# Will this change to a Trainium2 kernel pass its check?

The kernel runs 3 model parts in a row (gemma1b, dsv2, olmo1) on the 8 cores of one Trainium2 chip. It is written with Tile and Bass and kept as a source tree under src/, which a build step joins into one file. The check builds it, runs it in the instruction-level simulator with the race detector on, and compares the outputs with a reference. The source before the change passes.

## The change

~~~diff
--- a/src/common/stream.py
+++ b/src/common/stream.py
@@ -5,15 +5,13 @@
     def __init__(self, k, depth=16):
         self.k, self.depth, self.count = k, depth, 0
         self.ring = [k.tc.alloc_semaphore(f"stream{i}") for i in range(depth)]
-        self.total = [0] * depth
     def load(self, out, in_, after=(), run=None):
         sp = self.k.sp
         sp.wait(after)
-        slot, self.count = self.count % self.depth, self.count + 1
-        sp.wait(Mark(self.ring[slot], self.total[slot]))
-        split = run and len(out.shape) == 3
-        for o, i in [(out[:, t, :], in_[:, t, :]) for t in range(out.shape[1])] if split else [(out, in_)]:
-            sp.eng.dma_start(out=o, in_=i, **({"max_dma_last_dim": run} if run else {})).then_inc(self.ring[slot], 16)
-            self.total[slot] += 16
-        return Mark(self.ring[slot], self.total[slot])
+        turn, slot = divmod(self.count, self.depth)
+        self.count += 1
+        if turn:
+            sp.wait(Mark(self.ring[slot], 16 * turn))
+        sp.eng.dma_start(out=out, in_=in_, **({"max_dma_last_dim": run} if run else {})).then_inc(self.ring[slot], 16)
+        return Mark(self.ring[slot], 16 * (turn + 1))
 
--- a/src/dsv2/attend.py
+++ b/src/dsv2/attend.py
@@ -10,7 +10,6 @@
     t = mm(k, s[:, keys - 128 : keys], k.c["ident"], k.c["tri"], False, True, mark=True)
     k.m["d_scores", g, h] = (s, t, sb[f"d_prob{g}"][:, h, :], sb[f"d_probn{g}"][:, h, :])
 def softmax(k, g, banks):
-    k.act.wait(k.m["y", 2].read if g else None)
     done, reads = row_softmax(k, f"d{g}", [k.m["d_scores", g, 0], k.m["d_scores", g, 1]], SCALE)
     for h in (0, 1):
         k.m["d_prob", g, h], k.banks.free[banks[h]] = done[h], reads[h]
@@ -27,7 +26,7 @@
     for b in range(g + 1):
         t = mm(k, out, sb["d_v"][:, b, 128 * h : 128 * h + 128], sb[f"d_probT{g}"][:, h, 128 * b : 128 * b + 128], b == 0, b == g, mark=b == g)
     k.act.wait(t, k.m["d_mix", 0].read if g else None)
-    e = k.banks.free[bank] = act_copy(k, sb["d_mix_src"][:, h, :], out)
-    if h:
-        k.m["d_mix", g] = k.exchange.gather(sb[f"d_mix{g}"][:], sb["d_mix_src"][:], "R p h t -> S p R h t", after=[e, k.m["y0b", 2] if g else None])
+    k.m["d_mix_src", g] = k.banks.free[bank] = act_copy(k, sb["d_mix_src"][:, h, :], out)
+def send(k, g, after=()):
+    k.m["d_mix", g] = k.exchange.gather(k.sb[f"d_mix{g}"][:], k.sb["d_mix_src"][:], "R p h t -> S p R h t", after=[k.m["d_mix_src", g], *after])
 
--- a/src/dsv2/fold.py
+++ b/src/dsv2/fold.py
@@ -1,15 +1,16 @@
 from src.common.kit import ACT, ALU, BF
 from src.common.ops import activate, copy, stt, ts, turn
 def _pairs(out, src, temp):
-    if out.shape[1] == 192:
+    if out.shape[1] == 576:
         return [(out, src, temp)]
     by_head = lambda a: a.rearrange("p (h c) -> p h c", h=2)
     return [(by_head(out[:, 0:256]), by_head(src)[:, :, 0:128], by_head(temp)[:, :, 0:128]),
             (by_head(out[:, 256:384]), by_head(src)[:, :, 128:192], by_head(temp)[:, :, 128:192])]
 def fold_tile(k, what, j):
-    sb, dve, g, room = k.sb, k.dve, k.g["d_a"], ("fold", "fold2")[j % 2]
-    dest, raw, n = sb[f"d_{what}"], sb[f"d_{what}_raw"], {"wkv": 192, "wq": 384}[what]
-    temp, ready = sb[room][:, 0:n], [k.m.get(f"d_{what}_raw"), k.m.get(("loaded", f"d_{what}_raw")), k.m["gains"]]
+    sb, dve, g, room = k.sb, k.dve, k.g["d_a"], {"wkv": ("fold_kv0", "fold_kv1"), "wq": ("fold", "fold2")}[what][j % 2]
+    dest, raw, n = sb[f"d_{what}"], sb[f"d_{what}_raw"], {"wkv": 576, "wq": 384}[what]
+    loaded = [k.m["d_wkv_raw", i] for i in (j, j + 9) if i < 16] if what == "wkv" else k.m["loaded", "d_wq_raw"]
+    temp, ready = sb[room][:, 0:n], [loaded, k.m["gains"]]
     dve.wait(ready)
     if j < 7:
         k.act.wait(ready, k.m.get(("folded", room)))
@@ -19,7 +20,7 @@
             a = stt(dve, out, src, g[:, j : j + 1], t, ALU.mult, ALU.add)
         else:
             a = ts(dve, out, src, g[:, j : j + 1], ALU.mult)
-    k.m["folded"] = k.m["folded", room] = k.m[f"d_{what}"] = a
+    k.m["folded", what] = k.m["folded", room] = k.m[f"d_{what}"] = a
 def fold_lift(k, j):
     k.act.wait(k.m["loaded", "d_lift"], k.m["gains"])
     k.m["d_lift"] = activate(k, k.sb["d_lift"][:, j, :], k.sb["d_lift"][:, j, :], ACT.Copy, scale=k.g["d_c"][:, j : j + 1])
--- a/src/dsv2/inputs.py
+++ b/src/dsv2/inputs.py
@@ -1,4 +1,3 @@
-import concourse.bass as bass
 from src.common.consts import Batch
 from src.common.kit import BF
 from src.common.stream import tiles
@@ -8,17 +7,19 @@
     for name in ("cos", "sin"):
         batch.load(k.sb.tiny(f"d_{name}", [128, 2, 32], BF)[:], k.ins[f"dsv2_{name}"].rearrange("(i p) c -> p i c", p=128))
     k.m["dsv2_small"] = batch.mark()
+KV_PARTS = ((0, 4), (9, 13), (4, 9), (13, 16))
 def load_kv(k, after=()):
-    kv, raw = tiles(k.ins["dsv2_w_kv"], 0, 16), k.sb["d_wkv_raw"]
-    k.m["d_wkv_raw"] = [k.stream.load(raw[:, :, 0:128], kv[:, :, bass.ds((k.sp_pid // 2) * 128, 128)], after),
-                        k.stream.load(raw[:, :, 128:192], kv[:, :, 512:576])]
+    for k0, k1 in KV_PARTS:
+        e = k.stream.load(k.sb["d_wkv_raw"][:, k0:k1, :], tiles(k.ins["dsv2_w_kv"], k0, k1), after)
+        for j in range(k0, k1):
+            k.m["d_wkv_raw", j] = e
 def load_tiles(k, name, k0, k1, after=()):
     out = {"w_q": "d_wq_raw", "w_lift": "d_lift", "w_o": "d_wo"}[name]
-    k.m.setdefault(("loaded", out), []).append(k.stream.load(k.sb[out][:, k0:k1, :], tiles(k.ins[f"dsv2_{name}"], k0, k1), after, run=512))
+    k.m.setdefault(("loaded", out), []).append(k.stream.load(k.sb[out][:, k0:k1, :], tiles(k.ins[f"dsv2_{name}"], k0, k1), after))
 def load_up(k, name, k0, after=()):
     k1 = k0 + 4
     out = k.sb[f"d_{name}"][:, FF * k0 : FF * k1].rearrange("p (k c) -> p k c", c=FF)
-    k.m.setdefault(f"d_{name}", []).append(k.stream.load(out, tiles(k.ins[f"dsv2_w_{name}"], k0, k1), after, run=684))
+    k.m.setdefault(f"d_{name}", []).append(k.stream.load(out, tiles(k.ins[f"dsv2_w_{name}"], k0, k1), after))
 def pad(k, after):
     k.pool.wait(after)
     for name in ("d_gate", "d_up"):
@@ -31,5 +32,5 @@
     for j in hidden:
         rows = 128 if j < 5 else HIDDEN[5][1]
         src = k.ins["dsv2_w_down"][128 * j : 128 * j + rows, :]
-        k.m.setdefault("d_down", []).append(k.stream.load(k.sb["d_down"][0:rows, j, :], src, [after, k.m["folded"], k.m["d_down zeros"]], run=512))
+        k.m.setdefault("d_down", []).append(k.stream.load(k.sb["d_down"][0:rows, j, :], src, [after, k.m["folded", "wq"], k.m["latents", 1], k.m["d_down zeros"]], run=1024))
 
--- a/src/dsv2/lift.py
+++ b/src/dsv2/lift.py
@@ -2,13 +2,13 @@
 from src.common.norms import column_sums
 from src.common.ops import activate, mm, rsqrt, tt
 def _latents(k, g, j):
-    return k.sb[f"kvT{g}"][:, 128 * j : 128 * j + 128]
+    return k.sb[f"kvT{g}"][:, j, :]
 def latent_squares(k, g):
     k.m["lat_sq", g] = []
     for j in range(4):
         out, x = k.sb[f"lat_sq{g}"][:, j, :], _latents(k, g, j)
         lane = (k.act, k.dve)[j % 2]
-        lane.wait(k.m["kvT", g])
+        lane.wait(k.m["kvT", g][j])
         k.m["lat_sq", g].append(tt(lane, out, x, x, ALU.mult) if j % 2 else activate(k, out, x, ACT.Square))
 def keys(k, g, h, bank):
     w = k.sb["d_lift"][:].rearrange("p k (h c) -> p k h c", h=2)
--- a/src/dsv2/plan.py
+++ b/src/dsv2/plan.py
@@ -2,26 +2,28 @@
 from src.dsv2.config import FF, GROUPS, PAD
 def place(k):
     row = k.sb.row
-    row("C", 0, ("d_wq", [128, 9, 384], BF), ("d_wkv", [128, 9, 192], BF), ("d_lift", [128, 4, 512], BF), ("d_wo", [128, 16, 256], BF),
-        ("d_down", [128, 6, 2048], BF))
-    at = row("C", 24704, ("d_wq_raw", [128, 16, 384], BF), ("d_wkv_raw", [128, 16, 192], BF))
-    assert at <= k.sb.at["d_down"] + 5 * 4096
+    row("C", 0, ("d_wq", [128, 9, 384], BF), ("d_lift", [128, 4, 512], BF), ("d_wo", [128, 16, 256], BF), ("d_wkv", [128, 9, 576], BF))
+    row("C", 22656, ("d_down", [128, 6, 2048], BF))
+    at = row("C", 29568, ("d_wq_raw", [128, 16, 384], BF))
+    assert k.sb.at["d_wkv"] + 9 * 576 * 2 <= 29568 and at <= k.sb.at["d_down"] + 5 * 4096
+    row("A", 0, ("d_wkv_raw", [128, 16, 576], BF))
     row("A", 0, ("d_gate", [128, 16 * FF + PAD], BF), ("d_up", [128, 16 * FF + PAD], BF))
     at = row("D", 43712, *((f"yr{h}", [128, 8, 11, 16], BF) for h in (0, 1)),
-             *((f"kv_src{h}", [128, 64], BF) for h in (0, 1)), *((f"k_raw{h}", [128, 128], BF) for h in (0, 1)),
-             ("qn", [128, 2, 256], BF), ("q_raw", [128, 256], BF), ("q_rot", [128, 256], BF))
-    assert at <= 52416
-    at = row("D", 52416, *((f"kvT{h}", [128, 512], BF) for h in (0, 1)), ("d_t1", [128, 128], F32),
+             *((f"kvT{h}", [128, 4, 128], BF) for h in (0, 1)), *((f"k_raw{h}", [128, 128], BF) for h in (0, 1)))
+    at = row("D", at + 256, ("qn", [128, 2, 256], BF), ("q_raw", [128, 256], BF), ("q_rot", [128, 256], BF), ("d_t1", [128, 128], F32),
         ("d_t2", [128, 128], F32), ("d_cosT", [128, 256], BF), ("d_sinT", [128, 256], BF), ("d_mix_src", [128, 2, 128], BF),
         ("k_rot", [128, 256], BF), ("kn", [128, 2, 256], BF), ("fold", [128, 384], F32))
-    assert k.sb.at["fold"] == 58560 and at <= 60096
-    row("D", k.sb.at["k_rot"], ("fold2", [128, 384], F32))
+    assert k.sb.at["fold"] == 58304 and at <= 60096
+    row("D", 56768, ("fold2", [128, 384], F32))
+    for i, place_ in enumerate((0, 8704)):
+        row("D", place_, (f"fold_kv{i}", [128, 576], F32))
     row("D", 60096, ("x2", [128, 2, 256], F32))
     row("D", 0, ("lat_sq0", [128, 4, 128], BF), ("lat_r0", [128, 128], F32), ("d_prob0", [128, 2, 128], F32), ("d_probn0", [128, 2, 128], BF),
         ("d_probT0", [128, 2, 128], BF), ("d_v", [128, 2, 256], BF), ("d_mix0", [128, 8, 2, 128], BF))
     row("D", 8704, ("lat_sq1", [128, 4, 128], BF), ("lat_r1", [128, 128], F32), ("d_probn1", [128, 2, 256], BF), ("d_probT1", [128, 2, 256], BF))
     row("D", 13312, ("d_mix1", [128, 8, 2, 128], BF))
-    row("D", 17408, ("xg1", [128, 8, 258], BF), ("d_prob1", [128, 2, 256], F32))
+    row("D", 17408, ("xg1", [128, 8, 258], BF))
+    row("D", 0, ("d_prob1", [128, 2, 256], F32))
     row("D", 27136, ("xg0", [128, 8, 258], BF), ("xg_src", [128, 2, 258], BF))
     row("D", 12288, ("x2_sq", [128, 2, 256], BF))
     row("D", 0, ("r2", [128, 256], F32), ("d_a", [128, 6, 128], BF))
--- a/src/dsv2/project.py
+++ b/src/dsv2/project.py
@@ -1,4 +1,3 @@
-import concourse.bass as bass
 from src.common.kit import ALU, F32
 from src.common.ops import mm, tt
 from src.dsv2.config import YT
@@ -6,19 +5,22 @@
     return k.sb[f"yr{g}"][:, :, 0:9, :]
 def r_of(k, g):
     return k.sb[f"yr{g}"].bitcast(F32)[:].rearrange("p r a b -> p r (a b)")[:, :, 72:88]
-def latents(k, g, bank):
-    sb, out, y = k.sb, k.banks.acc(bank, 128, 192), y_of(k, g)
-    k.pe.wait(k.m["yr", g], k.m["d_wkv"], k.banks.free[bank])
-    for kt in range(YT):
-        mm(k, out[:, 0:64], sb["d_wkv"][:, kt, 0:128], y[:, bass.ds(k.pe_parity * 4, 4), kt, :], kt == 0, kt == YT - 1)
-    for kt in range(YT):
-        t = mm(k, out[:, 64:192], sb["d_wkv"][:, kt, 64:192], y[:, :, kt, :], kt == 0, kt == YT - 1, mark=kt == YT - 1)
-    k.dve.wait(t, k.m["yr", g])
-    quarter = lambda a: a.rearrange("p (a b) -> p a b", a=4)
-    e = tt(k.dve, quarter(sb[f"kv_src{g}"][:]), quarter(out[:, 0:64]), r_of(k, g)[:, bass.ds(k.dve_pid % 2 * 4, 4), :], ALU.mult)
-    k.m["kvT", g] = k.exchange.gather(sb[f"kvT{g}"][:].rearrange("p (r t) -> p r t", r=8), sb[f"kv_src{g}"][:], "R p t -> S p R t", after=[e])
-    every = lambda a: a.rearrange("p (a b) -> p a b", a=8)
-    k.m["k_raw", g] = k.banks.free[bank] = tt(k.dve, every(sb[f"k_raw{g}"][64:128, :]), every(out[64:128, 64:192]), r_of(k, g)[64:128], ALU.mult)
+def latents(k, g, banks):
+    sb, y, every = k.sb, y_of(k, g), lambda a: a.rearrange("p (a b) -> p a b", a=8)
+    k.m["kvT", g] = []
+    for j in range(5):
+        bank = banks[j % 2]
+        out, first = k.banks.acc(bank, 128, 128), 128 * j if j < 4 else 448
+        k.pe.wait(k.m["yr", g], k.m["d_wkv"], k.banks.free[bank])
+        for kt in range(YT):
+            t = mm(k, out, sb["d_wkv"][:, kt, first : first + 128], y[:, :, kt, :], kt == 0, kt == YT - 1, mark=kt == YT - 1)
+        k.dve.wait(t, k.m["yr", g])
+        if j < 4:
+            e = k.banks.free[bank] = tt(k.dve, every(sb[f"kvT{g}"][:, j, :]), every(out), r_of(k, g), ALU.mult)
+            k.m["kvT", g].append(e)
+        else:
+            k.m["k_raw", g] = k.banks.free[bank] = tt(k.dve, every(sb[f"k_raw{g}"][64:128, :]), every(out[64:128, :]), r_of(k, g)[64:128], ALU.mult)
+    k.m["latents", g] = t
 def _cols(g):
     return slice(128 * g, 128 * g + 128)
 def query_tile(k, g, part, bank):
--- a/src/gemma1b/inputs.py
+++ b/src/gemma1b/inputs.py
@@ -42,9 +42,9 @@
 def load_down(k, k0, k1, after=()):
     down, n, full = k.ins["gemma1b_w_down"], HIDDEN[-1][1], min(k1, 6)
     if k0 < full:
-        k.m.setdefault("w_down", []).append(k.stream.load(k.sb["w_down"][:, k0:full, :], tiles(down, k0, full), after, run=576))
+        k.m.setdefault("w_down", []).append(k.stream.load(k.sb["w_down"][:, k0:full, :], tiles(down, k0, full), after))
     if k1 == 7:
-        k.m.setdefault("w_down", []).append(k.stream.load(k.sb["w_down"][0:n, 6, :], down[768:864, :], after, run=576))
+        k.m.setdefault("w_down", []).append(k.stream.load(k.sb["w_down"][0:n, 6, :], down[768:864, :], after))
 def pad(k):
     for name in ("w_gate", "w_up"):
         k.m["pad"] = k.pool.done(k.nc.gpsimd.memset(k.sb[name][:, KT * FF : KT * FF + PAD], 0.0))
--- a/src/gemma1b/mlp.py
+++ b/src/gemma1b/mlp.py
@@ -1,8 +1,8 @@
 from src.common.kit import ACT, ALU
 from src.common.ops import act_copy, activate, copy, mm, tt
 from src.gemma1b.config import EACH, FF, HIDDEN, KT
-def up_tile(k, g, j, banks, slot):
-    sb, pe, (h0, size) = k.sb, k.pe, HIDDEN[j]
+def up_tile(k, g, j, banks):
+    sb, pe, (h0, size), slot = k.sb, k.pe, HIDDEN[j], j % 2
     for w, bank in zip(("w_gate", "w_up"), banks):
         pe.wait(k.m["hT", g], k.m[w, int(j > 3)], k.m["pad"], k.banks.free[bank])
         for kt in range(KT):
--- a/src/gemma1b/plan.py
+++ b/src/gemma1b/plan.py
@@ -24,7 +24,7 @@
     for g in range(GROUPS):
         row("D", BLOCK * g + 4096, (f"y_src{g}", [128, 8, KT, EACH], BF), (f"y_dst{g}", [128, 8, KT, EACH], BF))
     row("D", BLOCK * 2, ("hT2", [128, 8, KT, EACH], BF), ("hid2", [128, 7, 128], BF), ("gate2", [128, 7, 128], BF))
-    at = row("D", 43712, *(x for g in (0, 1) for x in ((f"hT{g}", [128, 8, KT, EACH], BF), (f"hid{g}", [128, 7, 128], BF))),
+    at = row("D", 43712, *((f"hT{g}", [128, 8, KT, EACH], BF) for g in (0, 1)), *((f"hid{g}", [128, 7, 128], BF) for g in (0, 1)),
              ("act1", [128, 2, 128], BF))
-    assert at <= 52416
+    assert at <= 58304
 
--- a/src/phases/dsv2.py
+++ b/src/phases/dsv2.py
@@ -2,80 +2,79 @@
 from src.gemma1b import finish
 from src.gemma1b import mlp as g_mlp
 from src.phases.mlp import gemma1b_down, late, late_gelu
-def queries(k, g, banks, rot_bank):
+def queries(k, g, banks):
     for part, bank in zip((2, 0, 1), banks):
         project.query_tile(k, g, part, bank)
-    project.rotate_queries(k, g, rot_bank)
+    project.rotate_queries(k, g, banks[0])
 def lift_half(k, g, banks):
     a, b, c, d = banks
     lift.latent_squares(k, g)
+    lift.latent_scales(k, g, c)
     lift.keys(k, g, 0, a)
     lift.keys(k, g, 1, b)
-    lift.latent_scales(k, g, c)
-    lift.values(k, g, d)
     lift.scale_keys(k, g, 0, a)
     lift.scale_keys(k, g, 1, b)
+    lift.values(k, g, d)
 def stream_for_mlp(k, part):
     if part == 0:
-        inputs.load_up(k, "gate", 0, [k.m["x1", 2], k.m["y_attn", 1]])
+        inputs.load_up(k, "gate", 0, [k.m["y", 0].ready, k.m["x1", 2], k.m["y_attn", 1], k.m["folded", "wkv"]])
         inputs.load_up(k, "gate", 4, k.m["y", 1].ready)
-        inputs.load_up(k, "gate", 8)
+        inputs.load_up(k, "gate", 8, k.m["yr", 1].ready)
+        inputs.load_up(k, "gate", 12)
+        inputs.load_tiles(k, "w_o", 0, 16)
+        inputs.load_up(k, "up", 0)
     elif part == 1:
-        inputs.load_up(k, "gate", 12, k.m["kvT", 0].ready)
-        inputs.load_tiles(k, "w_o", 0, 8)
-        inputs.load_tiles(k, "w_o", 8, 16)
-        for name, k0 in (("up", 0), ("up", 4), ("up", 8), ("up", 12)):
-            inputs.load_up(k, name, k0)
+        inputs.load_up(k, "up", 4, k.m["d_mix", 0].ready)
+        inputs.load_up(k, "up", 8)
+        inputs.load_up(k, "up", 12)
     else:
-        inputs.load_down(k, range(6), k.m["d_mix", 0].ready)
+        inputs.load_down(k, range(6), k.m["xg", 0])
 def first_half(k):
-    project.latents(k, 0, 4)
-    stream_for_mlp(k, 1)
-    late(k, 3)
-    finish.start(k, 1, 7)
+    project.latents(k, 0, (4, 5))
+    project.query_tile(k, 0, 2, 6)
     project.rotate_keys(k, 0, 5)
-    queries(k, 0, (4, 5, 4), 5)
-    finish.end(k, 1, 6)
-    late(k, 4)
-    finish.send(k, 1, 7)
-    late(k, 5)
-    late(k, 6)
-    lift_half(k, 0, (4, 5, 2, 3))
+    lift_half(k, 0, (4, 7, 2, 3))
+    project.rotate_queries(k, 0, 6)
+    project.query_tile(k, 0, 0, 0)
+    project.query_tile(k, 0, 1, 1)
     attend.scores(k, 0, 0, 6)
     attend.scores(k, 0, 1, 7)
     attend.softmax(k, 0, (6, 7))
-    project.latents(k, 1, 0)
-    project.rotate_keys(k, 1, 1)
-    queries(k, 1, (5, 0, 1), 5)
+    project.latents(k, 1, (4, 5))
     attend.turn_probs(k, 0, 0, 2)
     attend.turn_probs(k, 0, 1, 3)
     attend.mix(k, 0, 0, 6)
     attend.mix(k, 0, 1, 7)
-    stream_for_mlp(k, 2)
+    attend.send(k, 0)
+def second_half(k):
+    project.query_tile(k, 1, 2, 0)
+    project.rotate_keys(k, 1, 1)
+    lift_half(k, 1, (4, 5, 2, 3))
+    project.rotate_queries(k, 1, 0)
+    project.query_tile(k, 1, 0, 1)
+    project.query_tile(k, 1, 1, 6)
+    late(k, 4)
+    out.w_o(k, 0, 7)
+    out.residual(k, 0, 7)
+    late(k, 5)
+    out.send(k, 0, 6)
+    mlp.zero_rows(k)
+    late(k, 6)
+    finish.spread_rows(k, 0)
+    attend.scores(k, 1, 0, 4)
+    attend.scores(k, 1, 1, 5)
     late_gelu(k)
     g_mlp.late_product(k, 2)
-    finish.spread_rows(k, 0)
-def second_half(k):
-    gemma1b_down(k, 2, (0, 1, 2))
-    lift_half(k, 1, (4, 5, 0, 1))
-    out.w_o(k, 0, 3)
-    out.residual(k, 0, 3)
-    attend.scores(k, 1, 0, 4)
-    attend.scores(k, 1, 1, 5)
-    out.send(k, 0, 2)
-    mlp.zero_rows(k)
+    attend.softmax(k, 1, (4, 5))
+    gemma1b_down(k, 2)
     finish.spread_rows(k, 1)
-    attend.softmax(k, 1, (4, 5))
-    finish.turn_all_rows(k, 0, (0, 1))
-    finish.start(k, 2, 6)
-    finish.end(k, 2, 7)
-    attend.turn_probs(k, 1, 0, 2)
+    attend.turn_probs(k, 1, 0, 4)
     attend.turn_probs(k, 1, 1, 3)
-    attend.mix(k, 1, 0, 0)
-    attend.mix(k, 1, 1, 1)
+    finish.turn_all_rows(k, 0, (6, 7))
 def dsv2_attention(k):
     stream_for_mlp(k, 0)
     first_half(k)
+    stream_for_mlp(k, 1)
     second_half(k)
-    finish.turn_all_rows(k, 1, (2, 3))
+    stream_for_mlp(k, 2)
 
--- a/src/phases/last.py
+++ b/src/phases/last.py
@@ -1,5 +1,5 @@
 from src.common import act_tables
-from src.common.warm import warm
+from src.dsv2 import attend as attend_d
 from src.dsv2 import mlp, out, rows
 from src.gemma1b import finish
 from src.olmo1 import attend, inputs, project
@@ -11,12 +11,17 @@
     def down(g, *quads, banks=(0, 1, 2, 3)):
         for n in quads:
             mlp.down(k, g, n // 2, n % 2, banks[n], n % 2 == 1)
-    act_tables.use(k, "silu")
     out.start_scales(k, 0)
-    warm(k, 5, 5)
-    out.end_scales(k, 0, 5)
+    attend_d.mix(k, 1, 0, 4)
+    attend_d.mix(k, 1, 1, 5)
+    finish.turn_all_rows(k, 1, (2, 3))
+    out.end_scales(k, 0, 6)
     for j in range(6):
         up(0, j)
+    finish.start(k, 2, 6)
+    finish.end(k, 2, 7)
+    attend_d.send(k, 1, [k.m["y0b", 2]])
+    act_tables.use(k, "silu")
     mlp.silu(k, 0)
     mlp.product(k, 0)
     up(1, 0)
@@ -26,7 +31,7 @@
     project.prepare(k)
     out.send(k, 1, 4)
     k.m["kT free"] = [k.m["up done", 2], k.m["rows", "y0_0"], k.m["rows", "y0_1"]]
-    inputs.load_keys(k, 0, k.m["query", 1, 1])
+    inputs.load_keys(k, 0, [k.m["query", 1, 1], k.m["kn", 1, 1], k.m["d_v", 1]])
     for i in range(3):
         inputs.load_projection(k, i, k.m["down 1", 2])
     inputs.load_keys(k, 1, [k.m["kn", 1, 1], k.m["d_v", 1], k.m["d_out", 1]])
--- a/src/phases/mlp.py
+++ b/src/phases/mlp.py
@@ -9,51 +9,59 @@
     inputs.load_down(k, 3, 7)
     d_inputs.load_kv(k)
     d_inputs.load_tiles(k, "w_lift", 0, 4)
-def gemma1b_down(k, g, banks):
+    d_inputs.load_tiles(k, "w_q", 0, 16, [k.m["head scale", "q", 1], k.m["xo"]])
+def gemma1b_down(k, g, banks=(0, 1, 2)):
     for c in range(3):
         mlp.down_part(k, g, c, banks[c], c == 1)
+def beside_up(k, n):
+    return {
+        0: [lambda: attend.turn_probs(k, 1, 4), lambda: attend.mix(k, 1, 5)],
+        1: [lambda: out.partial(k, 1, ((6, 0, 5, False), (7, 5, 4, True)))],
+        2: [lambda: fold.turn_tables(k, 4)],
+        9: [lambda: out.late_residual(k, 0, 4, 5)],
+        11: [lambda: out.late_residual(k, 1, 4, 5)],
+        12: [lambda: out.late_residual(k, 2, 4, 5)],
+        13: [lambda: out.late_residual(k, 3, 4, 5)],
+    }.get(n, []) + {
+        11: [lambda: fold.fold_tile(k, "wkv", 0), lambda: fold.fold_tile(k, "wkv", 1)],
+        12: [lambda: fold.fold_tile(k, "wkv", 2)],
+        13: [lambda: fold.fold_tile(k, "wkv", 3)],
+    }.get(n, [])
 def late(k, j):
     mlp.late_tile(k, 2, j, UP[j % 2])
 def gemma1b_mlp(k):
-    turns = iter(range(14))
-    def up(g, j):
-        n = next(turns) % 2
-        mlp.up_tile(k, g, j, UP[n], n)
-    up(0, 0)
-    attend.turn_probs(k, 1, 4)
-    attend.mix(k, 1, 5)
-    up(0, 1)
-    out.partial(k, 1, ((6, 0, 5, False), (7, 5, 4, True)))
-    up(0, 2)
-    fold.turn_tables(k, 4)
-    for j in (3, 4, 5, 6):
-        up(0, j)
-    up(1, 0)
-    up(1, 1)
-    gemma1b_down(k, 0, (4, 5, 6))
-    d_inputs.load_tiles(k, "w_q", 0, 16, [k.m["head scale", "q", 1], k.m["xo"], k.m["y", 0].ready])
-    for step in range(4):
-        up(1, 2 + step)
-        out.late_residual(k, step, 4, 5)
-        for j in (2 * step, 2 * step + 1):
-            fold.fold_tile(k, "wkv", j)
-    up(1, 6)
+    for n, (g, j) in enumerate([(g, j) for js in (range(4), range(4, 7)) for g in (0, 1) for j in js]):
+        mlp.up_tile(k, g, j, UP[j % 2])
+        for step in beside_up(k, n):
+            step()
     act_tables.use(k, "exp")
     d_inputs.pad(k, [k.m["x1", 2], k.m["y_attn", 1]])
+    for n, bank in enumerate((4, 5, 6, 7, 4, 5)):
+        mlp.down_part(k, n // 3, n % 3, bank, n % 3 == 1)
+        if n < 4:
+            fold.fold_tile(k, "wkv", n + 4)
+            fold.fold_lift(k, n)
+        if n == 3:
+            fold.fold_tile(k, "wkv", 8)
+        if n > 2:
+            fold.fold_tile(k, "wq", n - 3)
+    d_inputs.zero_down(k)
+    late(k, 0)
     finish.start(k, 0, 7)
-    mlp.down_part(k, 1, 0, 4, False)
-    finish.end(k, 0, 5)
-    fold.fold_tile(k, "wkv", 8)
-    mlp.down_part(k, 1, 1, 6, True)
-    finish.send(k, 0, 7)
-    mlp.down_part(k, 1, 2, 4, False)
-    d_inputs.zero_down(k)
-    for j in range(4):
-        fold.fold_lift(k, j)
-    for j in range(3):
-        late(k, j)
-        for i in range(3 * j, 3 * j + 3):
-            fold.fold_tile(k, "wq", i)
+    fold.fold_tile(k, "wq", 3)
+    finish.end(k, 0, 4)
+    late(k, 1)
+    finish.send(k, 0, 5)
+    fold.fold_tile(k, "wq", 4)
+    late(k, 2)
+    finish.start(k, 1, 6)
+    fold.fold_tile(k, "wq", 5)
+    finish.end(k, 1, 7)
+    fold.fold_tile(k, "wq", 6)
+    late(k, 3)
+    finish.send(k, 1, 4)
+    for j in (7, 8):
+        fold.fold_tile(k, "wq", j)
 def late_gelu(k):
     act_tables.use(k, "gelu")
     mlp.late_gelu(k, 2)
~~~

## Review

The diff moves the gather of d_mix into attend.send and drops the gather of kvT. The order of exchanges and their semaphores may change. Where is exchange.gather defined, and which calls over the whole of src/ use the exchange?

~~~text
$ grep -rnE 'exchange|def gather|def swap|def send' src
src/olmo1/project.py:13:def send(k):
src/olmo1/project.py:14:    k.m["y1T"] = k.exchange.gather(k.sb["y1T"][:], k.sb["y1b"][:, :, 0:48], "R p m t -> S p R m t", after=[k.m["y1b", 0, 1]])
src/olmo1/attend.py:59:        k.m["o_mix"] = k.exchange.gather(sb["o_mix"][:].rearrange("p r h b -> p r (h b)"), sb["o_q"][:], "R p f -> S p R f", after=[a])
src/olmo1/out.py:19:    k.m["rows", "y2"] = k.exchange.gather(k.rows["y2"][:, :, :], tok[:], "R p c -> S p R c", after=[a])
src/gemma1b/mlp.py:59:        k.m["y", g] = k.exchange.scatter(sb[f"y_dst{g}"][:], sb[f"y_src{g}"][:], "R p S k t -> S p R k t", after=[k.m["y part", g, i] for i in range(3)])
src/gemma1b/finish.py:21:def send(k, g, bank):
src/gemma1b/finish.py:27:    k.m["yr", g] = k.exchange.gather(sb[f"yr{g}"].bitcast(I32)[:].rearrange("p r a b -> p r (a b)"), src.bitcast(I32)[:].rearrange("p a b -> p (a b)"),
src/gemma1b/finish.py:56:def send_rows(k):
src/gemma1b/finish.py:57:    k.m["rows", "y0_2"] = k.exchange.gather(k.rows["y0_2"][:, :, :], k.y0_own[:, :], after=[k.m["y0 read"]])
src/gemma1b/out.py:23:    k.m["w parts", a] = k.exchange.scatter(flat("w_dst"), flat("w_src"), "R p S f -> S p R f", after=parts)
src/gemma1b/out.py:79:def send(k, g, after=()):
src/gemma1b/out.py:80:    k.m["hT", g] = k.exchange.gather(k.sb[f"hT{g}"][:], k.sb[f"h_src{g}"][:], "R p k t -> S p R k t", after=[k.m["h", g], *after])
src/phases/last.py:87:    k.pool.wait(k.exchange.all_read)
src/phases/attention.py:24:    k.exchange.prime()
src/schedule.py:11:    k.pool.wait(k.exchange.all_read)
src/common/kit.py:4:from src.common.exchange import Exchange
src/common/kit.py:26:        self.exchange = Exchange(self)
src/common/exchange.py:25:    def gather(self, out, in_, word=None, after=()):
src/dsv2/mlp.py:52:        k.m["d_y", g, i] = k.exchange.scatter(dst[:, :, i, :], src[:, :, i, :], "R p S t -> S p R t", after=[k.m["d_y part", g, i, b] for b in (0, 1)])
src/dsv2/mlp.py:55:        k.m["d_y", g, 0] = k.m["d_y", g, 1] = k.exchange.scatter(dst[:], src[:], "R p S i t -> S p R i t", after=parts)
src/dsv2/project.py:19:    k.m["kvT", g] = k.exchange.gather(sb[f"kvT{g}"][:].rearrange("p (r t) -> p r t", r=8), sb[f"kv_src{g}"][:], "R p t -> S p R t", after=[e])
src/dsv2/rows.py:10:    k.m["rows", name] = k.exchange.gather(k.rows[name][:, :, :], sb["y1_tok"][:, tile, at], "R p c -> S p R c", after=[e])
src/dsv2/attend.py:32:        k.m["d_mix", g] = k.exchange.gather(sb[f"d_mix{g}"][:], sb["d_mix_src"][:], "R p h t -> S p R h t", after=[e, k.m["y0b", 2] if g else None])
src/dsv2/out.py:27:def send(k, g, bank):
src/dsv2/out.py:35:    k.m["xg", g] = k.exchange.gather(sb[f"xg{g}"].bitcast(I32)[:], sb["xg_src"].bitcast(I32)[:, g, :], "R p c -> S p R c", after=[a, k.m["xg_src", g], *before])
~~~

The grep showed the class in src/common/exchange.py, gather at its line 25, and users in olmo1, gemma1b and dsv2. How does the exchange bind its semaphores and readers to the count of exchanges, and does the order or the parity of the sends matter?

~~~text
$ cat -n src/common/exchange.py | sed -n '1,75p'
1	from concourse import mybir
2	from src.common.lanes import Mark
3	F32 = mybir.dt.float32
4	class Exchange:
5	    def __init__(self, k):
6	        self.k, self.sends = k, 0
7	        self.all_read = []
8	    def _send(self, after, out, in_, **word):
9	        pool = self.k.pool
10	        pool.wait(after)
11	        n, self.sends = self.sends, self.sends + 1
12	        arrived, read = self.k.tc.alloc_semaphore(f"arrived{n}"), self.k.tc.alloc_semaphore(f"read{n}")
13	        trigger = pool.eng.remote_dma_broadcast_einops(out, in_, remote_sem=arrived, local_sem=read, **word)
14	        mark = Mark(arrived, trigger.ins.remote_sem_inc())
15	        mark.read = Mark(read, pool.eng.remote_dma_broadcast_local_sem_inc)
16	        mark.ready = after
17	        self.all_read.append(mark.read)
18	        return mark
19	    def prime(self):
20	        sb = self.k.sb
21	        if "prime_src" not in sb.tensors:
22	            self.k.m["prime_src"] = self.k.pool.done(self.k.nc.gpsimd.memset(sb.tiny("prime_src", [128, 2], F32)[:], 0.0))
23	        landing = sb.tiny(f"prime{self.sends}", [128, 8, 2], F32)
24	        self.all_read.append(self.gather(landing[:], sb["prime_src"][:], "R p c -> S p R c", after=[self.k.m["prime_src"]]))
25	    def gather(self, out, in_, word=None, after=()):
26	        return self._send(after, out, in_, repeat=word or "R p f -> S R p f")
27	    def scatter(self, out, in_, word, after=()):
28	        return self._send(after, out, in_, rearrange=word)
~~~

The exchange gives each send its own arrived and read semaphores, so no count is shared; no receiver is asked before a remote write. Landings rest on the marks that each sender waits for. Which tiles of src/gemma1b/plan.py share row D with fold_kv0 at 0, fold_kv1 at 8704, yr and kvT at 43712, and row A with d_wkv_raw at 0?

~~~text
$ cat -n src/gemma1b/plan.py | sed -n '1,32p'
1	from src.common.kit import BF, F32
2	from src.gemma1b.config import EACH, FF, GROUPS, KT, OWN, PAD
3	BLOCK = 8704
4	def place(k):
5	    row = k.sb.row
6	    row("A", 0, ("x_tok", [128, 3, 1152], BF), ("xT", [128, 9, 384], BF), ("w_k", [128, 9, 256], BF), ("w_v", [128, 9, 256], BF),
7	        ("w_q", [128, 9, 256], BF), ("w_o", [128, 2, 1152], BF),
8	        *((f"w_{way}{a}", [128, 8, 9, 16 - 8 * a], BF) for way in ("src", "dst") for a in (0, 1)))
9	    row("B", 0, ("w_gate", [128, KT * FF + PAD], BF), ("w_up", [128, KT * FF + PAD], BF), ("w_down", [128, 7, 1152], BF))
10	    row("B", 0, *((f"y0_side{g}", [128, KT, 128], BF) for g in (0, 1)), *((f"y0_rows{g}", [128, 1152], BF) for g in (0, 1)))
11	    row("C", 22656, ("junk", [128, 3, 1152], BF), ("x48", [48, 1152], BF))
12	    at = row("D", 0, ("mask", [128, 2, 384], BF), ("cos", [128, 3, 128], BF), ("sin", [128, 3, 128], BF), ("head_gains", [1, 512], BF),
13	             ("ck", [128, 3, 256], F32), ("sk", [128, 3, 256], F32), ("cq", [128, 2, 256], F32), ("sq", [128, 2, 256], F32),
14	             ("kT", [128, 2, 384], BF), ("qT", [128, 2, 192], BF), ("v", [128, 3, 256], BF), ("t1", [128, 2, 256], F32),
15	             ("t2", [128, 2, 256], F32), ("kr", [128, 2, 256], BF), ("prob", [128, 2, 384], F32), ("probn", [128, 2, 384], BF),
16	             ("probT", [128, 3, 192], BF))
17	    at = row("D", at, ("mixT", [128, 2, 192], BF), ("cos_q", [128, 2, 128], BF), ("sin_q", [128, 2, 128], BF))
18	    assert at <= 32768
19	    at = row("D", 32768, ("xo", [128, KT, OWN], BF), ("x1", [128, KT, OWN], F32), ("nsq", [128, KT, OWN], BF), ("yg", [128, KT, OWN], F32))
20	    for g in range(GROUPS):
21	        at = row("D", at, (f"h_src{g}", [128, KT, EACH], BF), (f"yr_src{g}", [128, KT + 2, EACH], BF))
22	    at = row("D", at, ("y0_tok", [16, 1152], BF))
23	    assert at <= 43712
24	    for g in range(GROUPS):
25	        row("D", BLOCK * g + 4096, (f"y_src{g}", [128, 8, KT, EACH], BF), (f"y_dst{g}", [128, 8, KT, EACH], BF))
26	    row("D", BLOCK * 2, ("hT2", [128, 8, KT, EACH], BF), ("hid2", [128, 7, 128], BF), ("gate2", [128, 7, 128], BF))
27	    at = row("D", 43712, *(x for g in (0, 1) for x in ((f"hT{g}", [128, 8, KT, EACH], BF), (f"hid{g}", [128, 7, 128], BF))),
28	             ("act1", [128, 2, 128], BF))
29	    assert at <= 52416
~~~

Row A holds x_tok at 0 to 6912, xT to 13824 and w_k to 18432, the very bytes of the new d_wkv_raw. In row C, junk and x48 lie at 22656 to 31872. The load of d_wkv_raw names no wait. The diff edits the loader in src/phases/mlp.py: what waits stand ahead of it on the queue?

~~~text
$ cat -n src/phases/mlp.py | sed -n '1,70p'
1	from src.common import act_tables
2	from src.dsv2 import fold
3	from src.dsv2 import inputs as d_inputs
4	from src.gemma1b import attend, finish, inputs, mlp, out
5	UP = ((0, 2), (1, 3))
6	def stream_for_dsv2(k):
7	    inputs.load_up(k, "w_up", 1, 0, 9, k.m["hT", 0])
8	    inputs.load_down(k, 0, 3)
9	    inputs.load_down(k, 3, 7)
10	    d_inputs.load_kv(k)
11	    d_inputs.load_tiles(k, "w_lift", 0, 4)
12	def gemma1b_down(k, g, banks):
13	    for c in range(3):
14	        mlp.down_part(k, g, c, banks[c], c == 1)
15	def late(k, j):
16	    mlp.late_tile(k, 2, j, UP[j % 2])
17	def gemma1b_mlp(k):
18	    turns = iter(range(14))
19	    def up(g, j):
20	        n = next(turns) % 2
21	        mlp.up_tile(k, g, j, UP[n], n)
22	    up(0, 0)
23	    attend.turn_probs(k, 1, 4)
24	    attend.mix(k, 1, 5)
25	    up(0, 1)
26	    out.partial(k, 1, ((6, 0, 5, False), (7, 5, 4, True)))
27	    up(0, 2)
28	    fold.turn_tables(k, 4)
29	    for j in (3, 4, 5, 6):
30	        up(0, j)
31	    up(1, 0)
32	    up(1, 1)
33	    gemma1b_down(k, 0, (4, 5, 6))
34	    d_inputs.load_tiles(k, "w_q", 0, 16, [k.m["head scale", "q", 1], k.m["xo"], k.m["y", 0].ready])
35	    for step in range(4):
36	        up(1, 2 + step)
37	        out.late_residual(k, step, 4, 5)
38	        for j in (2 * step, 2 * step + 1):
39	            fold.fold_tile(k, "wkv", j)
40	    up(1, 6)
41	    act_tables.use(k, "exp")
42	    d_inputs.pad(k, [k.m["x1", 2], k.m["y_attn", 1]])
43	    finish.start(k, 0, 7)
44	    mlp.down_part(k, 1, 0, 4, False)
45	    finish.end(k, 0, 5)
46	    fold.fold_tile(k, "wkv", 8)
47	    mlp.down_part(k, 1, 1, 6, True)
48	    finish.send(k, 0, 7)
49	    mlp.down_part(k, 1, 2, 4, False)
50	    d_inputs.zero_down(k)
51	    for j in range(4):
52	        fold.fold_lift(k, j)
53	    for j in range(3):
54	        late(k, j)
55	        for i in range(3 * j, 3 * j + 3):
56	            fold.fold_tile(k, "wq", i)
57	def late_gelu(k):
58	    act_tables.use(k, "gelu")
59	    mlp.late_gelu(k, 2)
60	    act_tables.use(k, "exp")
~~~

Ahead of load_kv, line 7 passes the wait for hT 0, and lines 8 and 9 pass none. The exchange grep printed src/phases/attention.py as the caller of prime. Does that phase call the loader of src/phases/mlp.py, and at what point among the reads of x_tok, xT and w_k?

~~~text
$ cat -n src/phases/attention.py | sed -n '1,80p'
1	from src.common import act_tables, consts
2	from src.common.warm import warm
3	from src.dsv2 import fold
4	from src.dsv2 import inputs as d_inputs
5	from src.gemma1b import attend, inputs, out, qkv, tables, turn_x
6	def first_loads(k):
7	    k.read_core_index()
8	    consts.load_ident(k)
9	    inputs.load_x(k, 0)
10	    consts.load_gain(k)
11	    inputs.load_x(k, 1)
12	    inputs.load_head_gains(k)
13	    inputs.load_keys(k)
14	    inputs.load_tables(k)
15	    act_tables.use(k, "exp")
16	    consts.fill(k)
17	    inputs.load_own(k)
18	    inputs.pad(k)
19	    consts.load_gains(k)
20	    inputs.load_mask(k)
21	    consts.load_rotation(k)
22	    d_inputs.load_small(k)
23	    consts.load_tables(k)
24	    k.exchange.prime()
25	    inputs.load_qkv(k, "w_q", k.m["x"][1])
26	    inputs.load_qkv(k, "w_v")
27	    inputs.load_last_x(k)
28	    inputs.load_out(k)
29	    for k0 in (0, 3, 6):
30	        inputs.load_up(k, "w_gate", 0, k0, k0 + 3)
31	    inputs.load_x48(k)
32	    for k0 in (0, 3):
33	        inputs.load_up(k, "w_up", 0, k0, k0 + 3)
34	def turn_and_project_keys(k):
35	    warm(k, 8, 5)
36	    consts.first_gain(k)
37	    turn_x.pick(k)
38	    turn_x.token_squares(k, 0)
39	    for kt in range(9):
40	        turn_x.turn_tile(k, kt)
41	        if kt > 2:
42	            qkv.keys(k, kt - 3)
43	        if kt == 2:
44	            turn_x.token_squares(k, 1)
45	            warm(k, 4, 5)
46	        if kt == 4:
47	            tables.spread_gains(k, 1)
48	        if kt > 4:
49	            tables.build_keys(k, 1, kt - 5)
50	    for kt in range(6, 9):
51	        qkv.keys(k, kt)
52	def first_queries(k):
53	    turn_x.token_ew(k, 0, 2)
54	    turn_x.own_ew(k, 0, 7)
55	    warm(k, 4, 5)
56	    qkv.scales(k, "k", 0)
57	    qkv.rotate(k, "k", 0, 0)
58	    qkv.scales(k, "k", 1)
59	    qkv.rotate(k, "k", 1, 1)
60	    qkv.project(k, "q", 0)
61	    qkv.scales(k, "q", 0)
62	    tables.build_queries(k, 1, 0)
63	    turn_x.token_scales(k, 0, 2)
64	    warm(k, 2, 6)
65	    qkv.turn_rotated(k, "k", 0, 0)
66	    warm(k, 2, 6)
67	    qkv.rotate(k, "q", 0, 0)
68	    qkv.turn_rotated(k, "k", 1, 1)
69	    qkv.project(k, "v", 0)
70	    qkv.values(k, 0)
71	    turn_x.token_squares(k, 2)
72	    qkv.turn_rotated(k, "q", 0, 0)
73	    turn_x.turn_rest(k, 0, 6)
74	    turn_x.turn_rest(k, 1, 4)
75	    attend.scores(k, 0, 2)
76	    attend.softmax(k, 0, 2)
77	    qkv.project(k, "v", 1)
78	    qkv.values(k, 1)
79	    turn_x.evict_rest(k, 0, 6)
80	    turn_x.evict_rest(k, 1, 4)
~~~

The attention phase showed the queue's earlier loads but not yet the call of stream_for_dsv2. Where in the rest of src/phases/attention.py does it stand, against the group 1 projections?

~~~text
$ cat -n src/phases/attention.py | sed -n '80,140p'
80	    turn_x.evict_rest(k, 1, 4)
81	    warm(k, 4, 3)
82	    attend.turn_probs(k, 0, 5)
83	    turn_x.turn_rest(k, 2, 3)
84	    turn_x.evict_rest(k, 2, 3)
85	    warm(k, 2, 2)
86	    attend.mix(k, 0, 7)
87	    turn_x.token_ew(k, 2, 3)
88	    out.partial(k, 0, ((0, 0, 3, False), (2, 3, 2, True), (3, 5, 2, False), (5, 7, 2, True)))
89	def second_queries(k):
90	    qkv.project(k, "k", 2)
91	    qkv.scales(k, "k", 2)
92	    turn_x.own_ew(k, 1, 7)
93	    qkv.rotate(k, "k", 2, 1)
94	    qkv.project(k, "q", 1)
95	    tables.build_queries(k, 1, 1)
96	    qkv.scales(k, "q", 1)
97	    qkv.rotate(k, "q", 1, 0)
98	    qkv.project(k, "v", 2)
99	    turn_x.token_scales(k, 2, 3)
100	    qkv.turn_rotated(k, "k", 2, 1)
101	    qkv.values(k, 2)
102	    consts.turn_gains(k, 5)
103	    turn_x.own_x(k, 2)
104	def residual(k):
105	    out.over_heads(k, 0, 0)
106	    out.first_norm(k, 0, 3)
107	    out.second_start(k, 0)
108	    qkv.turn_rotated(k, "q", 1, 0)
109	    out.second_squares(k, 0)
110	    out.second_start(k, 1)
111	    out.second_end(k, 0, 7)
112	    out.send(k, 0)
113	    fold.spread_tables(k)
114	    out.second_squares(k, 1)
115	    attend.scores(k, 1, 3)
116	    out.second_end(k, 1, 5)
117	    out.send(k, 1, [k.m["hT", 0]])
118	    attend.softmax(k, 1, 3)
119	    warm(k, 8, 2)
120	def gemma1b_attention(k):
121	    first_loads(k)
122	    turn_and_project_keys(k)
123	    first_queries(k)
124	    inputs.load_up(k, "w_up", 0, 6, 9, k.m["w parts", 0].ready)
125	    inputs.load_up(k, "w_gate", 1, 0, 9)
126	    second_queries(k)
127	    residual(k)
128	    act_tables.use(k, "gelu")
~~~

The printed tail of the attention phase does not call the loader. The tiles under d_wkv_raw, the junk and x48 tiles under d_wkv and d_wq_raw, and slot act1 need their readers and writers. Which lines of src/gemma1b touch x_tok, xT, w_k, junk, x48, act1 or xo?

~~~text
$ grep -rnE '"x_tok"|"xT"|f"w_\{|"w_k"|"junk"|"x48"|"act1"|"xo"|\("?"hT|up done|"head scale"|k\.m\["(h|x1)",' src/gemma1b
src/gemma1b/inputs.py:16:        batch.load(k.sb["x_tok"][:, i, :], x[:, i, :])
src/gemma1b/inputs.py:19:    k.m["x"].append(k.stream.load(k.sb["x_tok"][:, 2, :], k.ins["gemma1b_x"][256:384, :]))
src/gemma1b/inputs.py:23:    batch = Batch(k, k.act, "w_k")
src/gemma1b/inputs.py:24:    batch.load(*_by_row(k, "w_k"))
src/gemma1b/inputs.py:25:    k.m["w_k"] = batch.mark()
src/gemma1b/inputs.py:34:    x, x48 = k.ins["gemma1b_x"], k.sb["x48"]
src/gemma1b/inputs.py:35:    k.m["x48"] = [k.stream.load(x48[16 * g : 16 * g + 16, :], x[bass.ds(k.sp_pid * 16 + 128 * g, 16), :]) for g in range(GROUPS)]
src/gemma1b/mlp.py:13:            a = k.banks.free[bank] = activate(k, sb["act1"][0:size, slot, :], k.banks.acc(bank, size, 128), ACT.Gelu_apprx_tanh)
src/gemma1b/mlp.py:15:    e = tt(k.dve, sb[f"hid{g}"][0:size, j, :], sb["act1"][0:size, slot, :], k.banks.acc(banks[1], size, 128), ALU.mult)
src/gemma1b/mlp.py:29:    k.m["up done", g] = t
src/gemma1b/turn_x.py:12:        t = turn(k, k.banks.turn(b, 128, 128, 128 * i), k.sb["x_tok"][:, i, bass.ds(kt, 128, step=KT)], k.c["ident"], mark=i == 1)
src/gemma1b/turn_x.py:13:    out, src, gain = k.sb["xT"][:, kt, 0:256], k.banks.turn(b, 128, 256), k.g["g_a"][:, kt : kt + 1]
src/gemma1b/turn_x.py:18:    k.m.setdefault("xT", []).append(e)
src/gemma1b/turn_x.py:24:        k.m["rest", n] = turn(k, k.banks.turn(bank, 128, 128, 128 * (kt - 4 * n)), k.sb["x_tok"][:, 2, bass.ds(kt, 128, step=KT)],
src/gemma1b/turn_x.py:30:        e = activate(k, k.sb["xT"][:, kt, 256:384], src, ACT.Copy, scale=gain)
src/gemma1b/turn_x.py:40:    k.m["x_ssq", i] = activate(k, sb["junk"][:, i, :], sb["x_tok"][:, i, :], ACT.Square, accum=sb["x_ssq"][:, i : i + 1])
src/gemma1b/turn_x.py:69:    k.pe.wait(k.m["x48"], k.banks.free[bank])
src/gemma1b/turn_x.py:71:        t = turn(k, k.banks.turn(bank, 128, OWN, OWN * kt), k.sb["x48"][:, 128 * kt : 128 * kt + 128], k.c["ident"][0:48, 0:48], mark=kt == KT - 1)
src/gemma1b/turn_x.py:73:    k.m["xo"] = k.banks.free[bank] = copy(k.dve, k.sb["xo"][:], k.banks.turn(bank, 128, 432).rearrange("p (k t) -> p k t", k=KT))
src/gemma1b/plan.py:6:    row("A", 0, ("x_tok", [128, 3, 1152], BF), ("xT", [128, 9, 384], BF), ("w_k", [128, 9, 256], BF), ("w_v", [128, 9, 256], BF),
src/gemma1b/plan.py:8:        *((f"w_{way}{a}", [128, 8, 9, 16 - 8 * a], BF) for way in ("src", "dst") for a in (0, 1)))
src/gemma1b/plan.py:11:    row("C", 22656, ("junk", [128, 3, 1152], BF), ("x48", [48, 1152], BF))
src/gemma1b/plan.py:19:    at = row("D", 32768, ("xo", [128, KT, OWN], BF), ("x1", [128, KT, OWN], F32), ("nsq", [128, KT, OWN], BF), ("yg", [128, KT, OWN], F32))
src/gemma1b/plan.py:26:    row("D", BLOCK * 2, ("hT2", [128, 8, KT, EACH], BF), ("hid2", [128, 7, 128], BF), ("gate2", [128, 7, 128], BF))
src/gemma1b/plan.py:28:             ("act1", [128, 2, 128], BF))
src/gemma1b/finish.py:40:    k.pool.wait(k.m["yr", g], k.m["up done", 2], k.pool.last)
src/gemma1b/finish.py:45:    k.act.wait(k.m["up done", 2])
src/gemma1b/qkv.py:7:    w, n = k.sb[f"w_{what}"][:, kt, :], _rows(what, i)
src/gemma1b/qkv.py:9:        x = k.sb["xT"][:, kt, bass.ds(k.pe_parity + 256 * i, n, step=2)]
src/gemma1b/qkv.py:11:        x = k.sb["xT"][:, kt, 128 * i : 128 * i + 128]
src/gemma1b/qkv.py:14:    k.pe.wait(k.m["xT"][kt], k.m["w_k"], [k.banks.free[BANK["k", i]] for i in range(2)])
src/gemma1b/qkv.py:19:    k.pe.wait(k.m["xT rest" if late else "xT"], k.m[f"w_{what}"], k.banks.free[BANK[what, i]])
src/gemma1b/qkv.py:38:    k.act.wait(k.m["proj", what, i], k.m.get("junk"))
src/gemma1b/qkv.py:39:    a = k.m["junk"] = activate(k, sb["junk"][0:n, 0, 0:256], src, ACT.Square, accum=ssq)
src/gemma1b/qkv.py:42:    k.m["head scale", what, i] = rsqrt(k, rr, rr, ssq, 1.0 / 256, ew[0:n, i : i + 1])
src/gemma1b/qkv.py:46:    dve.wait(k.m["head scale", what, i], k.m["table", what] if what == "k" else k.m["table", what, i], k.m.get(("t free", slot)))
src/gemma1b/out.py:68:    k.dve.wait(a, k.m["xo"])
src/gemma1b/out.py:69:    b = k.m["x1", g] = tt(k.dve, sb["x1"][:, :, t], yg, sb["xo"][:, :, t], ALU.add)
src/gemma1b/out.py:74:    k.m["x1 sq", g] = squares(k, k.sb["x1"][:, :, own(g)], k.m["x1", g], norm_room(k, g)[0])
src/gemma1b/out.py:77:    k.m["h", g] = tt(k.dve, k.sb[f"h_src{g}"][:], norm_room(k, g)[1], over_tiles(scale, KT), ALU.mult)
(42 lines in all)
~~~

The diff changes the act1 slot from a running count to j % 2, and its new order puts tile 4 of group 1 after an even tile. What does up_tile in src/gemma1b/mlp.py wait for before it writes act1 again, and what does late_tile write?

~~~text
$ cat -n src/gemma1b/mlp.py | sed -n '1,62p'
1	from src.common.kit import ACT, ALU
2	from src.common.ops import act_copy, activate, copy, mm, tt
3	from src.gemma1b.config import EACH, FF, HIDDEN, KT
4	def up_tile(k, g, j, banks, slot):
5	    sb, pe, (h0, size) = k.sb, k.pe, HIDDEN[j]
6	    for w, bank in zip(("w_gate", "w_up"), banks):
7	        pe.wait(k.m["hT", g], k.m[w, int(j > 3)], k.m["pad"], k.banks.free[bank])
8	        for kt in range(KT):
9	            t = mm(k, k.banks.acc(bank, 128, 128), sb[w][:, FF * kt + h0 : FF * kt + h0 + 128], sb[f"hT{g}"][:, :, kt, :],
10	                   kt == 0, kt == KT - 1, mark=kt == KT - 1)
11	        if w == "w_gate":
12	            k.act.wait(t, k.m.get(("act1 free", slot)))
13	            a = k.banks.free[bank] = activate(k, sb["act1"][0:size, slot, :], k.banks.acc(bank, size, 128), ACT.Gelu_apprx_tanh)
14	    k.dve.wait(a, t)
15	    e = tt(k.dve, sb[f"hid{g}"][0:size, j, :], sb["act1"][0:size, slot, :], k.banks.acc(banks[1], size, 128), ALU.mult)
16	    k.banks.free[banks[1]] = k.m["act1 free", slot] = k.m["hid", g, j] = e
17	def late_tile(k, g, j, banks):
18	    sb, (h0, size) = k.sb, HIDDEN[j]
19	    for w, bank, out in (("w_gate", banks[0], sb["gate2"]), ("w_up", banks[1], sb[f"hid{g}"])):
20	        k.pe.wait(k.m["hT", g], k.banks.free[bank])
21	        for kt in range(KT):
22	            t = mm(k, k.banks.acc(bank, 128, 128), sb[w][:, FF * kt + h0 : FF * kt + h0 + 128], sb[f"hT{g}"][:, :, kt, :],
23	                   kt == 0, kt == KT - 1, mark=kt == KT - 1)
24	        lane = k.act if w == "w_gate" else k.dve
25	        lane.wait(t)
26	        src = k.banks.acc(bank, size, 128)
27	        e = k.banks.free[bank] = act_copy(k, out[0:size, j, :], src) if lane is k.act else copy(lane, out[0:size, j, :], src)
28	        k.m.setdefault(("late", g), []).append(e)
29	    k.m["up done", g] = t
30	LATE = ((slice(0, 128), slice(0, 6)), (slice(0, HIDDEN[-1][1]), slice(6, 7)))
31	def late_gelu(k, g):
32	    k.act.wait(k.m["late", g])
33	    for rows, tiles in LATE:
34	        k.m["late gelu"] = activate(k, k.sb["gate2"][rows, tiles, :], k.sb["gate2"][rows, tiles, :], ACT.Gelu_apprx_tanh)
35	def late_product(k, g):
36	    sb = k.sb
37	    k.dve.wait(k.m["late gelu"])
38	    for rows, tiles in LATE:
39	        hid = sb[f"hid{g}"][rows, tiles, :]
40	        e = tt(k.dve, hid, sb["gate2"][rows, tiles, :], hid, ALU.mult)
41	    for j in range(len(HIDDEN)):
42	        k.m["hid", g, j] = e
43	def down_part(k, g, c, bank, on_act):
44	    sb, pe = k.sb, k.pe
45	    y = k.banks.acc(bank, 128, 384).rearrange("p (m s t) -> p m s t", m=3, s=8)
46	    pe.wait(k.m["w_down"], k.banks.free[bank])
47	    for m in range(3 * c, 3 * c + 3):
48	        for j, (_, size) in enumerate(HIDDEN):
49	            pe.wait(k.m["hid", g, j])
50	            t = mm(k, k.banks.acc(bank, 128, 128, 128 * (m - 3 * c)), sb["w_down"][0:size, j, 128 * m : 128 * m + 128], sb[f"hid{g}"][0:size, j, :],
51	                   j == 0, j == 6, mark=j == 6)
52	    lane = k.act if on_act else k.dve
53	    lane.wait(t)
54	    out = sb[f"y_src{g}"][:, :, 3 * c : 3 * c + 3, :].rearrange("p s m t -> p m s t")
55	    e = k.banks.free[bank] = act_copy(k, out, y) if on_act else copy(k.dve, out, y)
56	    k.m["y part", g, c] = e
57	    if c == 2:
58	        k.m["down 1", g] = t
59	        k.m["y", g] = k.exchange.scatter(sb[f"y_dst{g}"][:], sb[f"y_src{g}"][:], "R p S k t -> S p R k t", after=[k.m["y part", g, i] for i in range(3)])
60	def total(k, g, bank):
61	    y = k.banks.acc(bank, 128, KT * EACH)
62	    k.pe.wait(k.m["y", g], k.banks.free[bank])
~~~

Line 12 of gemma1b/mlp.py waits for act1 free, so the slot change is closed; load_kv stands behind hT 0, whose send follows the xT projections of second_queries. Open: remote landings beside group 1 attention, now unfinished in the last phase. Which tiles of src/dsv2/plan.py lie over d_prob1, d_v, d_mix1, d_probT1 and the d_y destinations?

~~~text
$ cat -n src/dsv2/plan.py | sed -n '1,60p'
1	from src.common.kit import BF, F32
2	from src.dsv2.config import FF, GROUPS, PAD
3	def place(k):
4	    row = k.sb.row
5	    row("C", 0, ("d_wq", [128, 9, 384], BF), ("d_wkv", [128, 9, 192], BF), ("d_lift", [128, 4, 512], BF), ("d_wo", [128, 16, 256], BF),
6	        ("d_down", [128, 6, 2048], BF))
7	    at = row("C", 24704, ("d_wq_raw", [128, 16, 384], BF), ("d_wkv_raw", [128, 16, 192], BF))
8	    assert at <= k.sb.at["d_down"] + 5 * 4096
9	    row("A", 0, ("d_gate", [128, 16 * FF + PAD], BF), ("d_up", [128, 16 * FF + PAD], BF))
10	    at = row("D", 43712, *((f"yr{h}", [128, 8, 11, 16], BF) for h in (0, 1)),
11	             *((f"kv_src{h}", [128, 64], BF) for h in (0, 1)), *((f"k_raw{h}", [128, 128], BF) for h in (0, 1)),
12	             ("qn", [128, 2, 256], BF), ("q_raw", [128, 256], BF), ("q_rot", [128, 256], BF))
13	    assert at <= 52416
14	    at = row("D", 52416, *((f"kvT{h}", [128, 512], BF) for h in (0, 1)), ("d_t1", [128, 128], F32),
15	        ("d_t2", [128, 128], F32), ("d_cosT", [128, 256], BF), ("d_sinT", [128, 256], BF), ("d_mix_src", [128, 2, 128], BF),
16	        ("k_rot", [128, 256], BF), ("kn", [128, 2, 256], BF), ("fold", [128, 384], F32))
17	    assert k.sb.at["fold"] == 58560 and at <= 60096
18	    row("D", k.sb.at["k_rot"], ("fold2", [128, 384], F32))
19	    row("D", 60096, ("x2", [128, 2, 256], F32))
20	    row("D", 0, ("lat_sq0", [128, 4, 128], BF), ("lat_r0", [128, 128], F32), ("d_prob0", [128, 2, 128], F32), ("d_probn0", [128, 2, 128], BF),
21	        ("d_probT0", [128, 2, 128], BF), ("d_v", [128, 2, 256], BF), ("d_mix0", [128, 8, 2, 128], BF))
22	    row("D", 8704, ("lat_sq1", [128, 4, 128], BF), ("lat_r1", [128, 128], F32), ("d_probn1", [128, 2, 256], BF), ("d_probT1", [128, 2, 256], BF))
23	    row("D", 13312, ("d_mix1", [128, 8, 2, 128], BF))
24	    row("D", 17408, ("xg1", [128, 8, 258], BF), ("d_prob1", [128, 2, 256], F32))
25	    row("D", 27136, ("xg0", [128, 8, 258], BF), ("xg_src", [128, 2, 258], BF))
26	    row("D", 12288, ("x2_sq", [128, 2, 256], BF))
27	    row("D", 0, ("r2", [128, 256], F32), ("d_a", [128, 6, 128], BF))
28	    row("D", 3584, ("y1_tok", [128, 2, 256], BF), *((f"d_hid{g}", [128, 6, n], BF) for g, (_, n) in enumerate(GROUPS)), ("y1b", [128, 2, 256], BF))
29	    row("D", 8704, *((f"d_y_src{g}", [128, 8, 2, n], BF) for g, (_, n) in enumerate(GROUPS)))
30	    for g, place_ in enumerate((58560, 43712, 32768)):
31	        row("D", place_, (f"d_y_dst{g}", [128, 8, 2, GROUPS[g][1]], BF))
~~~

Row C formerly ran d_wq to 6912, d_wkv to 10368, d_lift to 14464, d_wo to 22656; now d_lift ends at 11008, d_wo at 19200 and d_wkv at 29568. The olmo1 loads named in the src/phases/last.py hunk have waits fitted to that order. Where do the keys, projections and other olmo1 tensors land, and how are the loads shaped?

~~~text
$ grep -rnE 'row\(|BF\)|def load|stream\.load|Batch|GROUPS|KEYS|for .* in' src/olmo1
src/olmo1/inputs.py:5:def load_keys(k, chunk, after):
src/olmo1/inputs.py:6:    k.m["keys", chunk] = k.stream.load(k.sb["o_keys"][:, chunk % PLACES], _slots(k.ins["olmo1_k_past"], CHUNK * chunk, CHUNK), after)
src/olmo1/inputs.py:7:def load_projection(k, i, after):
src/olmo1/inputs.py:8:    k.m["o_w", i] = k.stream.load(k.sb["o_w"][:, i], tiles(k.ins[f"olmo1_w_{'qkv'[i]}"], 0, 16), after)
src/olmo1/inputs.py:9:def load_values(k, part, after):
src/olmo1/inputs.py:12:    k.m.setdefault("o_v", []).append(k.stream.load(out, _slots(k.ins["olmo1_v_past"], first, count), after))
src/olmo1/inputs.py:13:def load_wo(k, after):
src/olmo1/inputs.py:14:    k.m["o_wo"] = k.stream.load(k.sb["o_wo"][:], tiles(k.ins["olmo1_w_o"], 0, 16), after)
src/olmo1/project.py:10:    k.m["o_rot"] = stt(dve, sb.tiny("o_rot", [128, 128], BF)[:], k.c["swap128"], k.g["sin"], temp[:], ALU.mult, ALU.add)
src/olmo1/project.py:17:    mean, t = column_sums(k, bank, [y[:, j, :] for j in range(16)], sb["over2048"][:], [k.m["y1T"], k.m["over2048"]])
src/olmo1/project.py:26:    for part in (2 * i, 2 * i + 1):
src/olmo1/project.py:27:        for j in range(16):
src/olmo1/project.py:32:    var, t = column_sums(k, bank, [sb["o_sq"][:, j, :] for j in range(16)], sb["over2048"][:], [k.m["o_sq"]])
src/olmo1/plan.py:4:    row("B", 0, ("o_kT", [128, 96, 128], BF), ("o_w", [128, 3, 16, 256], BF))
src/olmo1/plan.py:5:    row("C", 0, ("o_keys", [128, 2, 32, 128], BF))
src/olmo1/plan.py:6:    at = row("C", 0, ("o_v0", [128, 64, 128], BF), ("o_c", [128, 16, 48], BF), ("o_sq", [128, 16, 48], BF), ("o_mix", [128, 8, 2, 48], BF))
src/olmo1/plan.py:8:    row("A", 44160, ("y1T", [128, 8, 2, 48], BF))
src/olmo1/plan.py:9:    row("D", 36864, ("o_v1", [128, 16, 128], BF))
src/olmo1/plan.py:10:    at = row("D", 46272, ("o_v2", [128, 16, 128], BF), ("o_wo", [128, 16, 256], BF))
src/olmo1/plan.py:12:    at = row("D", 40960, ("o_e", [96, 128], F32), ("o_p", [96, 128], BF), ("o_pT", [128, 96], BF), ("o_qk", [128, 4, 48], BF),
src/olmo1/plan.py:13:             ("o_vT", [128, 96], F32), ("o_q", [128, 96], BF), ("o_qxk", [128, 96], F32))
src/olmo1/plan.py:15:    row("D", 25600, ("o_cg", [128, 16, 48], BF))
src/olmo1/plan.py:16:    row("D", 31232, ("o_s", [128, 96], F32))
src/olmo1/attend.py:6:    for pair in range(first, last):
src/olmo1/attend.py:19:    top, e_new, total, w = (sb.tiny(f"o_{n}", [PAIRS, 1], F32) for n in ("top", "e_new", "total", "w_new"))
src/olmo1/attend.py:50:    pairs = [pair for pair in range(PAIRS) if (slot(pair) < CHUNK) == bool(part)]
src/olmo1/attend.py:52:    for pair in pairs:
src/olmo1/out.py:6:    for m in (0, 1):
src/olmo1/out.py:7:        for j in range(16):
src/olmo1/out.py:9:    y2 = sb.tiny("y2b", [128, 2, 48], BF)
src/olmo1/out.py:13:    tok = k.sb.tiny("y2_tok", [48, 256], BF)
src/olmo1/out.py:15:    for m in (0, 1):
src/olmo1/keys.py:6:    for i in range(8):
~~~

One o_keys place is 32 x 128 x 2 = 8192 bytes: chunk 0 covers d_wq and d_lift up to 8192, so its added waits fit; chunk 1 keeps d_out 1. In the src/phases/last.py hunk, which banks does up hold until silu?

~~~text
$ cat -n src/phases/last.py | sed -n '1,60p'
1	from src.common import act_tables
2	from src.common.warm import warm
3	from src.dsv2 import mlp, out, rows
4	from src.gemma1b import finish
5	from src.olmo1 import attend, inputs, project
6	from src.olmo1 import out as o_out
7	from src.phases.keys import turn_keys
8	from src.phases.mlp import UP
9	def dsv2_mlp_and_olmo1(k):
10	    up = lambda g, j: mlp.up_tile(k, g, j, UP[j % 2])
11	    def down(g, *quads, banks=(0, 1, 2, 3)):
12	        for n in quads:
13	            mlp.down(k, g, n // 2, n % 2, banks[n], n % 2 == 1)
14	    act_tables.use(k, "silu")
15	    out.start_scales(k, 0)
16	    warm(k, 5, 5)
17	    out.end_scales(k, 0, 5)
18	    for j in range(6):
19	        up(0, j)
20	    mlp.silu(k, 0)
21	    mlp.product(k, 0)
22	    up(1, 0)
23	    down(0, 0, 1, 2, 3, banks=(5, 6, 7, 5))
24	    out.w_o(k, 1, 4)
25	    out.residual(k, 1, 4)
26	    project.prepare(k)
27	    out.send(k, 1, 4)
28	    k.m["kT free"] = [k.m["up done", 2], k.m["rows", "y0_0"], k.m["rows", "y0_1"]]
29	    inputs.load_keys(k, 0, k.m["query", 1, 1])
30	    for i in range(3):
31	        inputs.load_projection(k, i, k.m["down 1", 2])
32	    inputs.load_keys(k, 1, [k.m["kn", 1, 1], k.m["d_v", 1], k.m["d_out", 1]])
33	    up(1, 1)
34	    turn_keys(k, (4, 5), 0, 1)
35	    up(1, 2), up(1, 3)
36	    turn_keys(k, (4, 5), 2, 3)
37	    inputs.load_keys(k, 2, k.m["keys read", 0])
38	    up(1, 4), up(1, 5)
39	    mlp.silu(k, 1)
40	    finish.turn_rows(k, 2, (4, 5))
41	    mlp.finish(k, 0, 6)
42	    project.send(k)
43	    inputs.load_wo(k, [k.m["y1b", 0, 1], k.m["d_mix", 1].read])
44	    inputs.load_values(k, 2, k.m["y0 read"])
45	    inputs.load_values(k, 3, ())
46	    mlp.product(k, 1)
47	    out.start_scales(k, 1)
48	    down(1, 0, 1, 2, 3)
49	    finish.send_rows(k)
50	    out.end_scales(k, 1, 5)
51	    act_tables.use(k, "exp")
52	    up(2, 0)
53	    up(2, 1)
54	    turn_keys(k, (6, 7), 4, 5)
55	    project.center(k, 4)
56	    for i in range(3):
57	        project.project(k, i, 5)
58	    project.token_scales(k, 4)
59	    turn_keys(k, (6, 7), 6, 7)
60	    inputs.load_values(k, 1, k.m["keys read", 1])
~~~

Those lines do not show when up frees its banks; mix 1 and d_mix 1 stay ahead of out.w_o for group 1, and the load of o_wo waits for d_mix 1 read. Which lines of src/dsv2 set bank frees, name before, bass, folded or kvT, so that the dropped imports, the changed marks and the bank order can be checked?

~~~text
$ grep -rnE 'before|bass\.|"folded"|"kvT"|banks\.free|"y0b"|"d_mix"' src/dsv2
src/dsv2/inputs.py:13:    k.m["d_wkv_raw"] = [k.stream.load(raw[:, :, 0:128], kv[:, :, bass.ds((k.sp_pid // 2) * 128, 128)], after),
src/dsv2/inputs.py:34:        k.m.setdefault("d_down", []).append(k.stream.load(k.sb["d_down"][0:rows, j, :], src, [after, k.m["folded"], k.m["d_down zeros"]], run=512))
src/dsv2/mlp.py:6:    k.pe.wait(k.m["d_pad"], k.m[w], k.m["xg", h], k.banks.free[bank])
src/dsv2/mlp.py:24:        k.m["d_ab", g] = k.banks.free[bank] = tt(k.dve, out[0:size, j, 0:n], k.banks.acc(bank, size, n), sb["r2"][0:size, c0 : c0 + n], ALU.mult)
src/dsv2/mlp.py:40:    k.pe.wait(k.m["d_down"], k.m["d_hid", g], k.banks.free[bank])
src/dsv2/mlp.py:48:    e = k.banks.free[bank] = act_copy(k, out, y) if on_act else copy(k.dve, out, y)
src/dsv2/mlp.py:59:    k.pe.wait([k.m["d_y", g, i] for i in tiles], k.banks.free[bank])
src/dsv2/mlp.py:64:    e = k.banks.free[bank] = tt(k.dve, sb["y1b"][:, tile_, cols], y, sb["x2"][:, tile_, cols], ALU.add)
src/dsv2/project.py:11:    k.pe.wait(k.m["yr", g], k.m["d_wkv"], k.banks.free[bank])
src/dsv2/project.py:13:        mm(k, out[:, 0:64], sb["d_wkv"][:, kt, 0:128], y[:, bass.ds(k.pe_parity * 4, 4), kt, :], kt == 0, kt == YT - 1)
src/dsv2/project.py:18:    e = tt(k.dve, quarter(sb[f"kv_src{g}"][:]), quarter(out[:, 0:64]), r_of(k, g)[:, bass.ds(k.dve_pid % 2 * 4, 4), :], ALU.mult)
src/dsv2/project.py:19:    k.m["kvT", g] = k.exchange.gather(sb[f"kvT{g}"][:].rearrange("p (r t) -> p r t", r=8), sb[f"kv_src{g}"][:], "R p t -> S p R t", after=[e])
src/dsv2/project.py:21:    k.m["k_raw", g] = k.banks.free[bank] = tt(k.dve, every(sb[f"k_raw{g}"][64:128, :]), every(out[64:128, 64:192]), r_of(k, g)[64:128], ALU.mult)
src/dsv2/project.py:26:    k.pe.wait(k.m["yr", g], k.m["d_wq"], k.banks.free[bank])
src/dsv2/project.py:34:    k.m["query", g, part] = k.banks.free[bank] = e
src/dsv2/project.py:37:    k.pe.wait(ready, k.m["tables"], k.banks.free[bank])
src/dsv2/project.py:44:    b = k.banks.free[bank] = tt(dve, sb["d_t2"][:], acc[:, 0:128], sb["d_sinT"][:, _cols(g)], ALU.mult)
src/dsv2/rows.py:4:    k.pe.wait([k.m["y1b", g, m] for g in ((0, 1), (2,))[tile] for m in tiles], k.banks.free[bank])
src/dsv2/rows.py:9:    e = k.banks.free[bank] = copy(k.dve, sb["y1_tok"][:, tile, at], k.banks.turn(bank, 128, 128 * count))
src/dsv2/fold.py:15:        k.act.wait(ready, k.m.get(("folded", room)))
src/dsv2/fold.py:22:    k.m["folded"] = k.m["folded", room] = k.m[f"d_{what}"] = a
src/dsv2/fold.py:35:    k.pe.wait(k.m["wide"], k.banks.free[bank])
src/dsv2/fold.py:43:    k.m["d_tables"] = k.banks.free[bank] = from_psum("d_sinT", 256)
src/dsv2/fold.py:44:    k.m["folded", "fold"] = t
src/dsv2/lift.py:11:        lane.wait(k.m["kvT", g])
src/dsv2/lift.py:15:    k.pe.wait(k.m["kvT", g], k.m["d_lift"], k.banks.free[bank])
src/dsv2/lift.py:26:    k.m["lat_rows", g] = k.banks.free[bank] = rsqrt(k, rows[:], rows[:], k.banks.acc(bank, 128, 1, 128), 1.0, sb["eps"][:])
src/dsv2/lift.py:30:    k.m["kn", g, h] = k.banks.free[bank] = tt(k.dve, out, k.banks.acc(bank, 128, 128), k.sb[f"lat_r{g}"][:], ALU.mult)
src/dsv2/lift.py:33:    k.pe.wait(k.m["kvT", g], k.m["d_lift"], k.banks.free[bank])
src/dsv2/lift.py:37:    k.m["d_v", g] = k.banks.free[bank] = activate(k, k.sb["d_v"][:, g, :], k.banks.acc(bank, 128, 256), ACT.Copy, scale=k.sb[f"lat_rows{g}"][:])
src/dsv2/attend.py:6:    k.pe.wait([(k.m["kn", i, h], k.m["k_rot", i]) for i in range(g + 1)], k.m["query", g, h], k.m["q_rot", g], k.banks.free[bank])
src/dsv2/attend.py:16:        k.m["d_prob", g, h], k.banks.free[banks[h]] = done[h], reads[h]
src/dsv2/attend.py:19:    k.pe.wait(k.m["d_prob", g, h], k.banks.free[bank])
src/dsv2/attend.py:23:    k.m["d_probT", g, h] = k.banks.free[bank] = copy(k.dve, sb[f"d_probT{g}"][:, h, :], k.banks.turn(bank, 128, 128 * (g + 1)))
src/dsv2/attend.py:26:    k.pe.wait(k.m["d_probT", g, h], [k.m["d_v", i] for i in range(g + 1)], k.banks.free[bank])
src/dsv2/attend.py:29:    k.act.wait(t, k.m["d_mix", 0].read if g else None)
src/dsv2/attend.py:30:    e = k.banks.free[bank] = act_copy(k, sb["d_mix_src"][:, h, :], out)
src/dsv2/attend.py:32:        k.m["d_mix", g] = k.exchange.gather(sb[f"d_mix{g}"][:], sb["d_mix_src"][:], "R p h t -> S p R h t", after=[e, k.m["y0b", 2] if g else None])
src/dsv2/out.py:10:    k.pe.wait(k.m["d_mix", g], k.m["loaded", "d_wo"], k.banks.free[bank])
src/dsv2/out.py:20:        x = sb[f"yr{g}"][:, :, bass.ds((k.dve_pid * 2 + m) % YT, 1), :]
(47 lines in all)
~~~

The grep closed the marks: kvT readers use wait, which the diff feeds with a list; folded is read through a room or the renamed keys; bass stays in use in src/dsv2/project.py only in removed lines. Bank frees stand beside each reader. Unread: column_sums, norm scratch and the rest of src/phases/last.py. How does the check end?

## Verdict

1. The change computes all latents on each core, drops the kvT gather, and moves weights, folds and group 1 attention. 2. Landings: exchange.py 8-18 asks no receiver. yr0 (43712 to 46528) now covers part of hT1, but it follows y 0, and up tiles precede down parts on PE. d_mix0 follows yr 0 from every core, d_mix1 keeps y0b 2, which guards xg1 over hT2 and hid2. 3. d_wkv_raw covers x_tok, xT and w_k: load_kv stands behind hT 0, sent after the projections of second_queries. d_gate then waits for folded wkv. d_wq_raw over x48 waits for xo. 4. d_wkv (19200 to 29568) under d_down: load_down now waits for latents 1 and folded wq. 5. d_prob1 (0 to 2048) covers lat_sq0, lat_r0 and part of d_prob0; ACT writes after scores 1, which wait for kn of group 1, made on DVE after kn of group 0, the reader of lat_r0. It left y_src2, so the y 2 read wait is needless. 6. o_keys chunk 0 (8192 bytes) covers d_wq and part of d_lift; the load gained kn and d_v waits. 7. act1: line 12 waits for its slot. Banks: frees are set by the readers. 8. The weightiest risk, landings without the kvT exchange, comes out safe. Still open, judged likely harmless: the unsplit loads in the stream, the call site of stream_for_dsv2, norm scratch, and unread lines of last.py.

Forecast: passes.

## The check

~~~text
tile_stack_gemma1b_dsv2_olmo1.py: 47 modules, 1898 lines
Relative error of output 0 in the simulator: 5.175e-03
Relative error of output 1 in the simulator: 6.809e-03
Relative error of output 2 in the simulator: 7.753e-03
1 passed
~~~

## What the pass rests on

The check passed. The new d_wkv_raw lies over x_tok, xT and w_k, and load_kv relies on the wait for hT 0 ahead of it. The call site of stream_for_dsv2 was left unread. Where is it called, and which callers of load_up pass that wait?

~~~text
$ grep -rnE 'stream_for_dsv2|def load_up|def load_kv|load_up\(k, "w_|def own|k\.stream\.load\(k\.sb\[way|gemma1b_attention|gemma1b_mlp' src
src/gemma1b/inputs.py:38:def load_up(k, name, part, k0, k1, after=()):
src/gemma1b/turn_x.py:58:def own_ew(k, i, bank):
src/gemma1b/turn_x.py:68:def own_x(k, bank):
src/gemma1b/out.py:32:def own(g):
src/phases/mlp.py:6:def stream_for_dsv2(k):
src/phases/mlp.py:7:    inputs.load_up(k, "w_up", 1, 0, 9, k.m["hT", 0])
src/phases/mlp.py:32:def gemma1b_mlp(k):
src/phases/attention.py:30:        inputs.load_up(k, "w_gate", 0, k0, k0 + 3)
src/phases/attention.py:33:        inputs.load_up(k, "w_up", 0, k0, k0 + 3)
src/phases/attention.py:120:def gemma1b_attention(k):
src/phases/attention.py:124:    inputs.load_up(k, "w_up", 0, 6, 9, k.m["w parts", 0].ready)
src/phases/attention.py:125:    inputs.load_up(k, "w_gate", 1, 0, 9)
src/schedule.py:3:    attention.gemma1b_attention(k)
src/schedule.py:4:    mlp.stream_for_dsv2(k)
src/schedule.py:5:    mlp.gemma1b_mlp(k)
src/dsv2/inputs.py:11:def load_kv(k, after=()):
src/dsv2/inputs.py:19:def load_up(k, name, k0, after=()):
~~~

Is the only wait before d_inputs.load_kv inside the loader the hT 0 of line 7?

~~~text
$ cat -n src/phases/mlp.py | sed -n '1,16p'
1	from src.common import act_tables
2	from src.dsv2 import fold
3	from src.dsv2 import inputs as d_inputs
4	from src.gemma1b import attend, finish, inputs, mlp, out
5	UP = ((0, 2), (1, 3))
6	def stream_for_dsv2(k):
7	    inputs.load_up(k, "w_up", 1, 0, 9, k.m["hT", 0])
8	    inputs.load_down(k, 0, 3)
9	    inputs.load_down(k, 3, 7)
10	    d_inputs.load_kv(k)
11	    d_inputs.load_tiles(k, "w_lift", 0, 4)
12	    d_inputs.load_tiles(k, "w_q", 0, 16, [k.m["head scale", "q", 1], k.m["xo"]])
13	def gemma1b_down(k, g, banks=(0, 1, 2)):
14	    for c in range(3):
15	        mlp.down_part(k, g, c, banks[c], c == 1)
16	def beside_up(k, n):
~~~

The grep showed that src/schedule.py calls stream_for_dsv2 between attention and MLP, and line 7 names the one mark that the loader passes before load_kv, beside the ring waits of the stream. The preceding explicit wait is w parts 0 ready, printed at src/phases/attention.py line 124, before second_queries. Does removing hT 0 from line 7 expose the reads of xT and w_k?

The change places d_wkv_raw at row A, 0 to 18432, over x_tok, xT and w_k, and load_kv passes no wait of its own. The wait for hT 0 on the preceding w_up load holds the SP queue until the group 0 gather has arrived, whose send follows the group 1 query, key 2 and value 2 projections in second_queries. Without it the queue has passed w parts 0 ready, which precedes those projections, so the DMA writes of d_wkv_raw are unordered with PE reads of xT.

~~~diff
--- a/src/phases/mlp.py
+++ b/src/phases/mlp.py
@@ -4,7 +4,7 @@
 from src.gemma1b import attend, finish, inputs, mlp, out
 UP = ((0, 2), (1, 3))
 def stream_for_dsv2(k):
-    inputs.load_up(k, "w_up", 1, 0, 9, k.m["hT", 0])
+    inputs.load_up(k, "w_up", 1, 0, 9)
     inputs.load_down(k, 0, 3)
     inputs.load_down(k, 3, 7)
     d_inputs.load_kv(k)
~~~

The build likely succeeds and the simulator stops with a RaceCondition between a DMA write of d_wkv_raw in row A and a PE read of xT, or else of w_k, from the projections in second_queries.

~~~text
tile_stack_gemma1b_dsv2_olmo1.py: 47 modules, 1898 lines
E   concourse.bass_interp.WorkerRaceCondition: Worker process crashed during simulation: 1 (exit code 1), 2 (exit code 1), 3 (exit code 1), 4 (exit code 1), 5 (exit code 1), 6 (exit code 1), 7 (exit code 1), 8 (exit code 1)
E   Worker 1 raised bass_rust.RaceCondition: Single-core race (core 0)
E   WRITE(timed_kernel/d_wkv_raw_164) without proper synchronization with prior op READ(timed_kernel/w_k_96) which is PE instruction #135, but this WRITE is only synchronized with PE instructions through #134. The current op is SDMA packets on HWDGE queue of SP (qSPDynamicHW) engines 0,1,2,3,4,5,6,7,8,9,10,11,12,13,14,15 (#19 on engine 0).
E   Prior Instruction I-650 :  PE Matmult out=[dt.float32@bank4_set:[[512, 128], [1, 256]]] in=[dt.bfloat16@timed_kernel/w_k_96_set:[[2304, 128], [1, 256]], dt.bfloat16@timed_kernel/xT_95_set+256:[[3456, 128], [1, 128]]] start_tensor_calc=True stop_tensor_calc=False tile_size=(128, 128) tile_position=(0, 0)  layer=timed_kernel
E   Current Instruction I-879 :  SP DMACopy wait:S[stream3]>=16 out=[dt.bfloat16@timed_kernel/d_wkv_raw_164_set+5184:[[9216, 128], [576, 4], [1, 576]]] in=[dt.bfloat16@dsv2_w_kv_set+663552:[[576, 128], [73728, 4], [1, 576]]] queue=qSPDynamicHW mode=Copy oob_is_err=True cce_op=AluOpType.bypass single_packet=False ant_dge_precooked=True  update:S[stream3]+=16 layer=timed_kernel
E   Prior READ AP: PhysicalAccessPattern(ap=[[2304, 128], [1, 256]], offset=0, dtype=dt.bfloat16, dynamic_ap_info=None, memref='timed_kernel/w_k_96', memsetref='timed_kernel/w_k_96_set', shape_register=None, bass_ap=None)
E   Current WRITE AP: PhysicalAccessPattern(ap=[[9216, 128], [576, 4], [1, 576]], offset=5184, dtype=dt.bfloat16, dynamic_ap_info=None, memref='timed_kernel/d_wkv_raw_164', memsetref='timed_kernel/d_wkv_raw_164_set', shape_register=None, bass_ap=None)
E   Shadow view of prior READ:59
E   Shadow view of current WRITE:413
E   Prior Instruction Traceback:
E     File "test_sim_stack_gemma1b_dsv2_olmo1.py", line 1161, in test_tile_stack_gemma1b_dsv2_olmo1
E       _rtest()
E     File "test_sim_stack_gemma1b_dsv2_olmo1.py", line 867, in test_tile_stack_gemma1b_dsv2_olmo1
E       _ret = tile_stack_gemma1b_dsv2_olmo1_kernel(tc, ins, outs)
E     File "src/main.py:29, in tile_stack_gemma1b_dsv2_olmo1_kernel
E       schedule__run(k)
E     File "src/schedule.py:3, in schedule__run
E       phases_attention__gemma1b_attention(k)
E     File "src/phases/attention.py:126, in phases_attention__gemma1b_attention
E       phases_attention__second_queries(k)
E     File "src/phases/attention.py:90, in phases_attention__second_queries
E       gemma1b_qkv__project(k, "k", 2)
E     File "src/gemma1b/qkv.py:21, in gemma1b_qkv__project
E       k.m["proj", what, i] = gemma1b_qkv___mm(k, what, i, kt)
E     File "src/gemma1b/qkv.py:12, in gemma1b_qkv___mm
E       return common_ops__mm(k, k.banks.acc(gemma1b_qkv__BANK[what, i], n, 256), x, w, kt == 0, kt == gemma1b_config__KT - 1, mark=kt == gemma1b_config__KT - 1)
E     File "src/common/ops.py:3, in common_ops__mm
E       inst = k.nc.tensor.matmul(out, lhsT=lhsT, rhs=rhs, start=start, stop=stop)
E   Current Instruction Traceback:
E     File "test_sim_stack_gemma1b_dsv2_olmo1.py", line 1161, in test_tile_stack_gemma1b_dsv2_olmo1
E       _rtest()
E     File "test_sim_stack_gemma1b_dsv2_olmo1.py", line 867, in test_tile_stack_gemma1b_dsv2_olmo1
E       _ret = tile_stack_gemma1b_dsv2_olmo1_kernel(tc, ins, outs)
E     File "src/main.py:29, in tile_stack_gemma1b_dsv2_olmo1_kernel
E       schedule__run(k)
E     File "src/schedule.py:4, in schedule__run
E       phases_mlp__stream_for_dsv2(k)
E     File "src/phases/mlp.py:10, in phases_mlp__stream_for_dsv2
E       dsv2_inputs__load_kv(k)
E     File "src/dsv2/inputs.py:13, in dsv2_inputs__load_kv
...
E     File "src/common/stream.py:15, in load
E       sp.eng.dma_start(out=out, in_=in_, **({"max_dma_last_dim": run} if run else {})).then_inc(self.ring[slot], 16)
E   caused by RuntimeError: in instruction I-879: OpDebugInfo(OpDebugInfoData { op_name: None, tensorizer_id: None, filename: Some("tile_stack_gemma1b_dsv2_olmo1.py"), lineno: Some(143), bass_funcname: Some("common_stream__Stream.load"), kernel_name: Some("test_tile_stack_gemma1b_dsv2_olmo1:timed_kernel"), 
E   (The other workers' errors are in this exception's `raised`, and on stderr.)
1 failed
~~~

## Why

In the changed kernel d_wkv_raw lies in row A over x_tok, xT and w_k, and load_kv names no wait. In src/phases/mlp.py line 7 the w_up load ahead of it on the SP queue waits for the arrival of hT 0, whose send stands after second_queries. With that wait the check passed; without it, RaceCondition named a DMA write of d_wkv_raw against a PE matmul that reads w_k and xT in the key projection of second_queries. The runs do not isolate the other placements, the bank choices or the remote landings. In these runs, the load of d_wkv_raw named no wait and stood behind a wait given to an earlier load on the same queue; over tiles that PE read, it held with that wait and raced without it.

Read before the verdict: src/common/exchange.py:1-75, src/gemma1b/plan.py:1-32, src/phases/mlp.py:1-70, src/phases/attention.py:1-80, src/phases/attention.py:80-140, src/gemma1b/mlp.py:1-62, src/dsv2/plan.py:1-60, src/phases/last.py:1-60.
